# Will this change to a Trainium2 kernel pass its check?

The kernel runs 4 model parts in a row (lintf, samvit, mingru, tinystar) on the 8 cores of one Trainium2 chip. It is written with Tile and Bass and kept as a source tree under src/, which a build step joins into one file. The check builds it, runs it in the instruction-level simulator with the race detector on, and compares the outputs with a reference. The source before the change passes.

## The change

~~~diff
--- a/src/common/exchange.py
+++ b/src/common/exchange.py
@@ -30,7 +30,42 @@
     return _broadcast(p, name, every, mine, ready, repeat=pattern)
 def scatter(p, name, out, mine, ready, pattern="R p S f -> S p R f", **sizes):
     return _broadcast(p, name, out, mine, ready, rearrange=pattern, sizes=sizes or None)
-def swap(p, *sends):
+def probes(p, name, marks):
+    sems = [[p.tc.alloc_semaphore(f"{name}{i}_{r}", fresh=True) for r in range(8)] for i in range(len(marks))]
+    out = p.tc.alloc_semaphore(f"{name}_out", fresh=True)
+    buf = p.nc.dram_tensor("probe_" + name, [len(marks), 8, 64], p.t("ident").dtype)[:, :, :]
+    return sems, out, buf, marks
+def probe_arm(p, arm, pr):
+    sems, out, buf, marks = pr
+    pool = p.nc.gpsimd
+    rank = arm.logical % 8
+    here, there = (logical_to_physical_core_id(k) for k in (arm.logical, arm.logical - rank))
+    first, mask = CoreAddress.from_physical(there), get_dma_mask_from_physical(here, there)
+    n = bin(mask).count("1")
+    for i, m in enumerate(marks):
+        for x in flat(m):
+            pool.wait_ge(x.sem, x.count)
+        pool.remote_dma(buf[i, rank : rank + 1, :], p.t("ident")[0:1, 0:64], remote_sem=sems[i][rank], local_sem=out, pid=first.pnc, routing_id=first.rid, dma_engine_mask=mask)
+        for r in range(8):
+            add = (8 if r else 16) - (n if r == rank == 0 else 0)
+            if rank == 0 and r == 0:
+                add = 16 - n
+            elif rank == 0:
+                add = 0
+            else:
+                add = 16 if r == 0 else 8
+            if add:
+                pool.nop().then_inc(sems[i][r], add)
+        if n < 16:
+            pool.nop().then_inc(out, 16 - n)
+def probe_wait(p, pr, i, order):
+    sems, out, buf, marks = pr
+    for r in order:
+        p.nc.sync.wait_ge(sems[i][r], 16 if r == 0 else 8)
+def probe_end(p, pr):
+    sems, out, buf, marks = pr
+    p.foreign += [(out, 16 * len(marks), p.t("ident"))]
+def swap(p, *sends, probe=None):
     ends = [_semaphores(p, name) for name, *_ in sends]
     pool = p.nc.gpsimd
     for arm in pool.switch_core_id(n=CORES_PER_NODE):
@@ -39,6 +74,8 @@
             for m in flat(ready):
                 pool.wait_ge(m.sem, m.count)
             pool.remote_dma(theirs, mine, remote_sem=arrived, local_sem=sent, pid=peer.peer_pid, routing_id=peer.peer_routing_id, dma_engine_mask=peer.peer_dma_mask)
+        if probe:
+            probe_arm(p, arm, probe)
     n = bin(peer.peer_dma_mask).count("1")
     return [_track(p, arrived, n, theirs, sent, n, mine, ready) for (arrived, sent), (_, theirs, mine, ready) in zip(ends, sends)]
 def share(p, name, slots, mine, ready):
--- a/src/schedule.py
+++ b/src/schedule.py
@@ -62,9 +62,15 @@
             qk = s_attend.stage(p, l_mlp.output(p, 0, rows), lambda: rest.append(l_mlp.share(p, 1, side, parts[1])))
             folds = m_windows.prepare(p)
             mT = s_scores.stage(p, qk)
-            heads, others = exchange.swap(p, ("heads", t("s.other"), t("s.mT").rearrange("p j r -> p (j r)"), mT), rest[0])
+            p.stream.through("s.up2")
+            pr = exchange.probes(p, "pr", [mT, p.stream.mark("s.up1"), p.stream.mark("s.up2")])
+            heads, others = exchange.swap(p, ("heads", t("s.other"), t("s.mT").rearrange("p j r -> p (j r)"), mT), rest[0], probe=pr)
+            exchange.probe_wait(p, pr, 0, (0, 4, 1, 5, 2, 6, 3, 7))
             p.stream.through("m.wy", after=heads.ready)
             s_mlp.early(p, mT)
+            exchange.probe_wait(p, pr, 1, (0, 4, 1, 5, 2, 6, 3, 7))
+            exchange.probe_wait(p, pr, 2, (0, 4, 1, 5, 2, 6, 3, 7))
+            exchange.probe_end(p, pr)
             p.dve.after(heads.here)
             halves, tails = s_mlp.stage(p, heads)
             p.stream.through("t.kn1", after=halves.ready)
~~~

## Review

The diff adds probes, probe_arm, probe_wait and probe_end to src/common/exchange.py and gives swap a probe argument. How do swap, _semaphores and _track in that file count arrivals, and which increments reach a semaphore before the change?

~~~text
$ cat -n src/common/exchange.py | sed -n '1,80p'
1	from concourse.libnrt import CoreAddress, get_dma_mask_from_physical, logical_to_physical_core_id
2	from concourse.replica_groups import get_cc_xor_peer_info
3	from src.common.isa import GROUP
4	from src.common.lanes import Mark
5	CORES_PER_NODE = 128
6	TO_FIRST = 4 * 16 + 4 * 8
7	class Sent:
8	    def __init__(self, here, there, ready):
9	        self.here, self.there, self.ready = here, there, ready
10	def _semaphores(p, name):
11	    return [p.tc.alloc_semaphore(f"{name}_{end}", fresh=True) for end in ("in", "out")]
12	def _track(p, arrived, n, dst, sent, m, src, ready):
13	    p.foreign += [(arrived, n, dst), (sent, m, src)]
14	    return Sent(Mark(sent, m), Mark(arrived, n), flat(ready))
15	def flat(marks):
16	    if isinstance(marks, (list, tuple)):
17	        return [m for part in marks for m in flat(part)]
18	    return [] if marks is None else [marks]
19	def _broadcast(p, name, dst, src, ready, **how):
20	    arrived, sent = _semaphores(p, name)
21	    pool, last = p.nc.gpsimd, flat(ready)
22	    p.pool.after(last[:-1])
23	    if not p.entered:
24	        how["bir_kernel_barrier"], p.entered = GROUP, True
25	    trigger = pool.remote_dma_broadcast_einops(dst, src, remote_sem=arrived, local_sem=sent, **how)
26	    if last:
27	        trigger.wait_op(last[-1].sem, last[-1].count, "sem-ge")
28	    return _track(p, arrived, trigger.ins.remote_sem_inc(), dst, sent, pool.remote_dma_broadcast_local_sem_inc, src, ready)
29	def gather(p, name, every, mine, ready, pattern="R p f -> S p R f"):
30	    return _broadcast(p, name, every, mine, ready, repeat=pattern)
31	def scatter(p, name, out, mine, ready, pattern="R p S f -> S p R f", **sizes):
32	    return _broadcast(p, name, out, mine, ready, rearrange=pattern, sizes=sizes or None)
33	def swap(p, *sends):
34	    ends = [_semaphores(p, name) for name, *_ in sends]
35	    pool = p.nc.gpsimd
36	    for arm in pool.switch_core_id(n=CORES_PER_NODE):
37	        peer = get_cc_xor_peer_info(arm.logical, 4)
38	        for (arrived, sent), (_, theirs, mine, ready) in zip(ends, sends):
39	            for m in flat(ready):
40	                pool.wait_ge(m.sem, m.count)
41	            pool.remote_dma(theirs, mine, remote_sem=arrived, local_sem=sent, pid=peer.peer_pid, routing_id=peer.peer_routing_id, dma_engine_mask=peer.peer_dma_mask)
42	    n = bin(peer.peer_dma_mask).count("1")
43	    return [_track(p, arrived, n, theirs, sent, n, mine, ready) for (arrived, sent), (_, theirs, mine, ready) in zip(ends, sends)]
44	def share(p, name, slots, mine, ready):
45	    ends = [_semaphores(p, f"{name}{k}") for k in range(2)]
46	    pool, sent = p.nc.gpsimd, ends[0][1]
47	    for arm in pool.switch_core_id(n=CORES_PER_NODE):
48	        peer, self_ = get_cc_xor_peer_info(arm.logical, 4), CoreAddress.from_physical(logical_to_physical_core_id(arm.logical))
49	        slot = 1 - arm.logical % 8 // 4
50	        for m in flat(ready):
51	            pool.wait_ge(m.sem, m.count)
52	        for pid, rid, mask in ((peer.peer_pid, peer.peer_routing_id, peer.peer_dma_mask), (self_.pnc, self_.rid, 0xFFFF & ~peer.peer_dma_mask)):
53	            pool.remote_dma(slots[slot], mine, remote_sem=ends[slot][0], local_sem=sent, pid=pid, routing_id=rid, dma_engine_mask=mask)
54	    n = bin(peer.peer_dma_mask).count("1")
55	    p.foreign += [(ends[k][0], n, slots[k]) for k in range(2)] + [(sent, 16, mine)]
56	    return [Mark(end[0], n) for end in ends], Mark(sent, 16)
57	def to_first(p, name, pieces, ready):
58	    arrived, sent = _semaphores(p, name)
59	    pool = p.nc.gpsimd
60	    for arm in pool.switch_core_id(n=CORES_PER_NODE):
61	        rank = arm.logical % 8
62	        here, there = (logical_to_physical_core_id(k) for k in (arm.logical, arm.logical - rank))
63	        first, mask = CoreAddress.from_physical(there), get_dma_mask_from_physical(here, there)
64	        for m in flat(ready):
65	            pool.wait_ge(m.sem, m.count)
66	        for gathered, mine in pieces:
67	            pool.remote_dma(gathered[rank], mine(rank), remote_sem=arrived, local_sem=sent, pid=first.pnc, routing_id=first.rid, dma_engine_mask=mask)
68	        own = len(pieces) * bin(mask).count("1")
69	        if rank:
70	            pool.nop().then_inc(arrived, len(pieces) * TO_FIRST)
71	        if own < len(pieces) * 16:
72	            pool.nop().then_inc(sent, len(pieces) * 16 - own)
73	    for gathered, mine in pieces:
74	        p.foreign += [(arrived, len(pieces) * TO_FIRST, gathered), (sent, len(pieces) * 16, mine(0))]
75	    return Mark(sent, len(pieces) * 16)
~~~

Lines 1-80 of src/common/exchange.py show TO_FIRST as 4 arrivals of 16 plus 4 of 8, and swap counting popcount of the peer mask. Hazards to open from the diff: mask width per rank against waits of 8, semaphore supply, cross-core waits on sync. Which lines compute get_dma_mask_from_physical, named in the diff?

~~~text
$ grep -rnE 'get_dma_mask_from_physical|def logical_to_physical_core_id|def alloc_semaphore|fresh' lib/concourse
(library or docs, not printed)
~~~

Lines 1-80 of src/common/exchange.py also show that swap and to_first register their semaphores in p.foreign, while the diff registers for the probes the out semaphore and omits sems. From those names: where does src/ read foreign, and where are the stream methods through and mark and the tile ident set?

~~~text
$ grep -rnE 'foreign|def through|def mark|ident|nc\.sync|alloc_semaphore|class Stream|Stream\(' src
src/tinystar/query.py:14:    pool.tensor_copy(t("t.swap")[:, 0:64], t("ident")[:, 64:128])
src/tinystar/query.py:15:    pool.tensor_copy(t("t.swap")[:, 64:128], t("ident")[:, 0:64])
src/tinystar/query.py:64:            m = (lane if b == seqs[-1] else lane.quiet).matmul(out, t("ident")[:B, b : b + 1], t("t.vnew"), start=True, stop=True)
src/tinystar/total.py:6:    m = chain(p, out, [(t("ident")[:n, :n], t("t.shares")[:, r, :]) for r in range(8)], [shares.there, bank.free])
src/tinystar/attend.py:15:    ones = t("ident")[0:1, 0:1].to_broadcast([1, 128])
src/tinystar/attend.py:30:        k = (lane if j == 5 else lane.quiet).transpose(dst[:, j, :], t("t.pr")[:, g, j % 2, a : a + 128], t("ident"))
src/tinystar/attend.py:51:        k = (lane if g == 2 else lane.quiet).transpose(dst[:, 128 * g : 128 * g + 128], t("t.mix")[:, g, :], t("ident"))
src/tinystar/keys.py:11:            m = (lane if i == 2 else lane.quiet).transpose(dst[:, i * 128 : i * 128 + 128], src, t("ident"))
src/samvit/mlp.py:18:        steps = [(t("ident"), x[:, C.CHUNKS[c]]), bias_row(p, t("s.rows"), C.ROW_O, cols, 128)]
src/samvit/scores.py:29:        k = (lane if j == 2 else lane.quiet).transpose(dst[:, j, :], t("s.pr")[:, par, j, :], t("ident"))
src/schedule.py:46:            core = nc.sync.partition_id()
src/schedule.py:99:                p.foreign += [(m.sem, m.count, p.gathered[name]) for m in h2s.ready]
src/common/mm.py:13:    return (p.t("ident")[:n, i : i + 1].to_broadcast([n, rows]), stack[:n, cols])
src/common/mm.py:16:    return (stack[:n, cols], p.t("ident")[:n, i : i + 1].to_broadcast([n, rows]))
src/common/turn.py:6:    ident = p.t("ident")[:rows, :rows]
src/common/turn.py:12:            m = (lane if last else lane.quiet).transpose(dst[:, n * rows : (n + 1) * rows], src[:, s], ident)
src/common/warm.py:2:    ident = p.t("ident")
src/common/warm.py:3:    wide = ident.rearrange("p (a n) -> p a n", a=1).to_broadcast([128, 4, 128])
src/common/warm.py:7:        m = (lane if i == count - 1 else lane.quiet).matmul(out, ident, wide, start=True, stop=True)
src/common/outputs.py:3:    p.nc.sync.dma_start(out=long(out), in_=long(gathered))
src/common/stream.py:8:class Stream:
src/common/stream.py:11:        self.ring = [program.tc.alloc_semaphore(f"load{i}") for i in range(RING)]
src/common/stream.py:18:    def through(self, name, after=None):
src/common/stream.py:33:                self.nc.sync.wait_ge(mark.sem, mark.count)
src/common/stream.py:43:        if engine is self.nc.sync:
src/common/stream.py:52:            self.nc.sync.wait_ge(oldest.sem, oldest.count)
src/common/stream.py:54:    def mark(self, *names):
src/common/consts.py:6:    ("ident", (128, 128), BF16),
src/common/consts.py:15:    pool, ident, flip = p.pool, p.t("ident"), p.t("flip")
src/common/consts.py:16:    a = pool.memset(ident, 0.0)
src/common/consts.py:17:    p.ident_ready = pool.after(a).affine_select(ident, ident, [[-1, 128]], ALU.not_equal, 1.0, base=0, channel_multiplier=1)
src/common/vectors.py:36:        lane_ = p.pe.after(ready, p.ident_ready, p.bank[bank].free)
src/common/vectors.py:37:        m = (lane_ if i == len(todo) - 1 else lane_.quiet).transpose(dst[:, at : at + rows], stack[:, s], p.t("ident")[:rows, :rows])
src/common/thin.py:58:        m = (lane if k == tiles - 1 else lane.quiet).transpose(dst[:, tile(k)], src[:, k, :], p.t("ident"))
src/common/exchange.py:11:    return [p.tc.alloc_semaphore(f"{name}_{end}", fresh=True) for end in ("in", "out")]
src/common/exchange.py:13:    p.foreign += [(arrived, n, dst), (sent, m, src)]
src/common/exchange.py:55:    p.foreign += [(ends[k][0], n, slots[k]) for k in range(2)] + [(sent, 16, mine)]
src/common/exchange.py:74:        p.foreign += [(arrived, len(pieces) * TO_FIRST, gathered), (sent, len(pieces) * 16, mine(0))]
src/common/program.py:15:        self.lanes = {k: Lane(k, e, tc.alloc_semaphore("lane_" + k)) for k, e in engines.items()}
src/common/program.py:20:        self.stream = Stream(self)
(49 lines in all)
~~~

The two greps answered in part: lib/concourse/replica_groups.py line 18 imports get_dma_mask_from_physical and lib/concourse/tile_rust.pyi line 734 holds alloc_semaphore; the list for foreign was cut at 40 of 49 lines. Lines 8-54 of src/common/stream.py hold through and mark. What does sync issue and wait on there, and when do weight slots get reused?

~~~text
$ cat -n src/common/stream.py | sed -n '1,75p'
1	from src.common.isa import F32
2	from src.common.lanes import Mark
3	RING = 32
4	IN_FLIGHT = 4_000_000
5	class Batch:
6	    def __init__(self, name, loads, queue="sync"):
7	        self.name, self.loads, self.queue = name, loads, queue
8	class Stream:
9	    def __init__(self, program):
10	        self.nc = program.nc
11	        self.ring = [program.tc.alloc_semaphore(f"load{i}") for i in range(RING)]
12	        self.order, self.issued, self.parked = [], 0, {}
13	        self.begin()
14	    def begin(self):
15	        self.count, self.live, self.done, self.flying = [0] * RING, {}, [], []
16	    def add(self, batches):
17	        self.order += batches
18	    def through(self, name, after=None):
19	        self.hold(after)
20	        while True:
21	            batch = self.order.pop(0)
22	            self.issue(batch)
23	            if batch.name == name:
24	                return
25	    def park(self, batches):
26	        self.parked |= {b.name: b for b in batches}
27	    def unpark(self, *names):
28	        for name in names:
29	            self.issue(self.parked.pop(name))
30	    def hold(self, marks):
31	        for mark in marks if isinstance(marks, list) else [marks]:
32	            if mark is not None:
33	                self.nc.sync.wait_ge(mark.sem, mark.count)
34	    def issue(self, batch):
35	        self.live[batch.name] = self.load(batch.loads, getattr(self.nc, batch.queue))
36	    def load(self, loads, engine):
37	        slot = self.issued % RING
38	        self.issued += 1
39	        if self.count[slot]:
40	            engine.wait_ge(self.ring[slot], self.count[slot])
41	        self.count[slot] += 16 * len(loads)
42	        mark = Mark(self.ring[slot], self.count[slot])
43	        if engine is self.nc.sync:
44	            self.make_room(sum(size_of(dst) for dst, _ in loads), mark)
45	        for dst, src in loads:
46	            engine.dma_start(out=dst, in_=src).then_inc(self.ring[slot], 16)
47	        self.done += [(mark, dst) for dst, _ in loads]
48	        return mark
49	    def make_room(self, size, mark):
50	        while self.flying and sum(n for n, _ in self.flying) + size > IN_FLIGHT:
51	            _, oldest = self.flying.pop(0)
52	            self.nc.sync.wait_ge(oldest.sem, oldest.count)
53	        self.flying.append((size, mark))
54	    def mark(self, *names):
55	        return [self.live.get(n) for n in names]
56	    def finish(self, done):
57	        for mark, ap in self.done:
58	            t = ap.tensor
59	            done.setdefault((mark.sem, mark.count), []).append(t[tuple(slice(None) for _ in t.shape)])
60	def size_of(ap):
61	    n = 4 if ap.dtype == F32 else 2
62	    for k in ap.shape:
63	        n *= k
64	    return n
~~~

Lines 18-53 of src/common/stream.py show that through pops batches in order up to the named one, waits on nc.sync for after, and make_room waits only on older loads; when the bytes of a weight tile are reused is not shown there. From the diff's hunk in src/schedule.py: which batches stand in which order?

~~~text
$ cat -n src/schedule.py | sed -n '28,107p'
28	PLAN = [*consts.PLAN, *slots.PLAN, *l_plan.PLAN, *s_plan.PLAN, *m_plan.PLAN, *t_plan.PLAN]
29	def fill(p, core):
30	    s_small, s_weights = s_loads.batches(p, core)
31	    m_small, gates, m_wo, m_mlp_weights = m_loads.batches(p)
32	    t_small, keys, values, t_first, t_late = t_loads.batches(p, core)
33	    for small in (s_small, m_small, t_small):
34	        p.stream.park(small)
35	    for batches in (s_weights, gates, keys, m_wo, m_mlp_weights, t_first, values, t_late):
36	        p.stream.add(batches)
37	def run(tc, ins, outs):
38	    with ExitStack() as stack, tc.manual_schedule():
39	        p = Program(tc, ins, outs, PLAN, stack)
40	        t, nc = p.t, p.nc
41	        p.stream.add(l_loads.batches(p))
42	        side = nc.vector.snap(nc.vector.partition_id() // 4)
43	        p.gathered = slots.gathered(p)
44	        with p.section("stack"):
45	            p.stream.through("l.rows2")
46	            core = nc.sync.partition_id()
47	            fill(p, core)
48	            norm.roots(p)
49	            consts.make(p)
50	            nc.gpsimd.remote_dma_hostgen_rebase()
51	            k, mine = l_attend.stage(p)
52	            q, states = l_mix.summed(p, mine)
53	            s_attend.empty(p)
54	            p.stream.unpark("s.vec", "s.rows")
55	            p.stream.through("l.down1", after=states.ready)
56	            parts = l_mlp.stage(p, l_mix.stage(p, k, q, states), lambda: s_attend.ahead(p), lambda: s_attend.prepare(p))
57	            norm.roots(p)
58	            p.dve.after(states.here)
59	            (rows,) = exchange.swap(p, l_mlp.share(p, 0, side, parts[0]))
60	            p.stream.through("s.up1", after=rows.ready)
61	            rest = []
62	            qk = s_attend.stage(p, l_mlp.output(p, 0, rows), lambda: rest.append(l_mlp.share(p, 1, side, parts[1])))
63	            folds = m_windows.prepare(p)
64	            mT = s_scores.stage(p, qk)
65	            heads, others = exchange.swap(p, ("heads", t("s.other"), t("s.mT").rearrange("p j r -> p (j r)"), mT), rest[0])
66	            p.stream.through("m.wy", after=heads.ready)
67	            s_mlp.early(p, mT)
68	            p.dve.after(heads.here)
69	            halves, tails = s_mlp.stage(p, heads)
70	            p.stream.through("t.kn1", after=halves.ready)
71	            ready = m_windows.ahead(p)
72	            piece = m_windows.stage(p, folds, ready, halves.there)
73	            p.act.engine.preload_act_table(FN.Silu)
74	            pieces = exchange.gather(p, "pieces", t("m.pieces"), t("m.piece").rearrange("p k r -> p (k r)"), piece)
75	            p.stream.through("m.wo1", after=[pieces.here, rows.here, others.here])
76	            y0 = l_mlp.output(p, 1, others)
77	            y1 = m_windows.rows(p, tails.there)
78	            t_query.ahead(p)
79	            p.dve.after(p.stream.mark("t.vec")).tensor_scalar(t("t.eighth"), t("t.rows")[0:2, :], 0.125, None, ALU.mult)
80	            t_keys.turn(p, range(0, 5), (4, 5, 6, 7))
81	            warm.spin(p, 1, 2)
82	            g = m_scan.stage(p, pieces, ready)
83	            norm.roots(p)
84	            trail = exchange.scatter(p, "trail", t("m.gT"), t("m.g"), g)
85	            p.stream.through("t.down", after=trail.ready)
86	            own = lambda rank: t("l.y")[:, 1 - rank // 4, :]
87	            exchange.to_first(p, "y0", [(slots.by_rank(p.gathered["y0"]), own)], y0)
88	            m_mlp.early(p, y1)
89	            t_keys.turn(p, range(5, 12), (3, 4, 5, 6))
90	            warm.spin(p, 1, 1)
91	            y2 = m_mlp.stage(p, trail)
92	            t_query.prepare(p, pieces.here)
93	            q, k, hT = t_query.stage(p, y2)
94	            outs = [(slots.by_fours(p.gathered[name]), lambda rank, name=name: t("m." + name)) for name in ("y1", "y2")]
95	            mT = t_attend.stage(p, q, k, hT, lambda: exchange.to_first(p, "y1y2", outs, [y1, m_mlp.output(p)]))
96	            h2 = t_mlp.project(p, mT)
97	            h2s = exchange.gather(p, "h2s", t("t.h2s"), t("t.h2T").rearrange("p k r -> p (k r)"), h2)
98	            for name in ("y1", "y2"):
99	                p.foreign += [(m.sem, m.count, p.gathered[name]) for m in h2s.ready]
100	            t_mlp.rows(p)
101	            warm.spin(p, 6, 2)
102	            part = t_mlp.stage(p, h2s)
103	            shares = exchange.scatter(p, "shares", t("t.shares"), t("t.part"), part, "R p (S c) -> S p R c")
104	            exchange.gather(p, "all", t("t.all"), t("t.y"), t_total.stage(p, shares))
105	        with tc.If(core == 0):
106	            outputs.copy(p, p.outs[0], p.gathered["y0"], 8)
107	            outputs.copy(p, p.outs[1], p.gathered["y1"], 4)
~~~

Lines 59-66 of src/schedule.py show that loads up to m.wy were held on heads.ready, that is mT; the diff issues those up to s.up2 before that hold, behind rows.ready of line 60. Slots may be shared there. Which lines place s.up2 and its target tiles?

~~~text
$ grep -rnE 'up2|up1|"s\.up|s\.mT|m\.wy|PLAN|s\.pr"|s\.down|s\.wo' src/samvit
src/samvit/mlp.py:19:        steps += [(t("s.mT")[:, k, :], t("s.own")[:, k, cols], mT) for k in range(3)]
src/samvit/mlp.py:49:    hid = up_gelu(p, t("s.hid"), t("s.h2T"), t("s.up"), t("s.cols"), C.BIAS_UP, (1, 7, 0), h2, [p.stream.mark("s.up0", "s.up1", "s.up2")] * 3, units=hidden(12), order=ORDER)
src/samvit/mlp.py:54:        steps += [(t("s.hid")[:, j, :], t("s.down")[:, j, C.COLS[c]], hid[j], p.stream.mark(f"s.down{j // 4}")) for j in range(12)]
src/samvit/plan.py:4:PLAN = [
src/samvit/plan.py:19:        ("s.up", (128, 6, 1536), BF16),
src/samvit/plan.py:20:        ("s.down", (128, 12, 768), BF16),
src/samvit/plan.py:25:        ("s.mT", (128, 3, 128), BF16),
src/samvit/plan.py:33:        ("s.pr", (128, 2, 3, 128), BF16),
src/samvit/scores.py:16:    shifted, pr = t("s.shifted"), t("s.pr")
src/samvit/scores.py:29:        k = (lane if j == 2 else lane.quiet).transpose(dst[:, j, :], t("s.pr")[:, par, j, :], t("ident"))
src/samvit/scores.py:54:    p.bank[MIX].free = p.dve.after(marks[1], m).tensor_tensor(t("s.mT"), view(MIX), inverse, ALU.mult)
src/samvit/loads.py:23:        *[Batch(f"s.up{c}", pieces(t("s.up"), up, 2 * c, 2 * c + 2)) for c in range(3)],
src/samvit/loads.py:24:        *[Batch(f"s.down{c}", pieces(t("s.down"), down, 4 * c, 4 * c + 4, 2)) for c in range(3)],
~~~

src/samvit/loads.py line 23 loads s.up in three batches; s.up2 fills pieces 4 and 5 of the single tile s.up, shape (128, 6, 1536) at src/samvit/plan.py line 19. Addresses were not shown there. Which placement does src/samvit/plan.py give s.up, and which neighbours does it name?

~~~text
$ cat -n src/samvit/plan.py | sed -n '1,50p'
1	from src.common.arena import pack
2	from src.common.isa import BF16, F32
3	FIRST, A, M = "l_attend", "s_attend", "s_mlp"
4	PLAN = [
5	    *pack("const", 7360, (FIRST, M), [
6	        ("s.wide", (4, 768), BF16),
7	        ("s.tall", (6, 128), BF16),
8	        ("s.cols", (128, 66), F32),
9	        ("s.bup", (128, 12), BF16),
10	        ("s.rows", (3, 768), BF16),
11	        ("s.half", (3, 768), BF16),
12	    ]),
13	    *pack("w2", 0, (FIRST, M), [
14	        ("s.wq", (128, 6, 384), BF16),
15	        ("s.wk", (128, 6, 384), BF16),
16	        ("s.wv", (128, 6, 384), BF16),
17	        ("s.own", (128, 3, 768), BF16),
18	        ("s.far", (128, 3, 768), BF16),
19	        ("s.up", (128, 6, 1536), BF16),
20	        ("s.down", (128, 12, 768), BF16),
21	    ]),
22	    *pack("w4", 18432, (FIRST, A), [("s.hank", (128, 6, 224), BF16)]),
23	    *pack("act", 0, (A, M), [
24	        ("s.xn", (128, 768), BF16),
25	        ("s.mT", (128, 3, 128), BF16),
26	    ]),
27	    *pack("act", 4096, (A, M), [
28	        ("s.hT", (128, 6, 128), BF16),
29	        ("s.qT", (128, 3, 128), BF16),
30	        ("s.kT", (128, 3, 128), BF16),
31	        ("s.v", (128, 6, 64), BF16),
32	        ("s.top", (128, 2, 3), F32),
33	        ("s.pr", (128, 2, 3, 128), BF16),
34	        ("s.prT", (128, 2, 3, 128), BF16),
35	    ]),
36	    *pack("act", 11392, (A, A), [
37	        ("s.shifted", (128, 3, 128), F32),
38	        ("s.inverse", (128, 3, 128), F32),
39	    ]),
40	    *pack("act", 11392, (M, M), [
41	        ("s.xh", (128, 768), F32),
42	        ("s.h2T", (128, 6, 128), BF16),
43	        ("s.hid", (128, 12, 128), BF16),
44	        ("s.part", (128, 768), BF16),
45	    ]),
46	]
~~~

src/samvit/plan.py lines 13-21 give s.up a life from l_attend to s_mlp in w2; other tenants were not shown there, left open. The diff's waits total 16 + 7*8 = 72, against TO_FIRST 96 for the same senders, so some mask may exceed 8. How does the detector treat increments beyond a wait?

~~~text
$ grep -rnE '[Ss]emaphore[- ]race|SemaphoreRace|semaphore_race|different increments|ambiguous.*(wait|increment|semaphore)|unordered increment|def get_dma_mask_from_physical|satisf.*(increment|inc )' lib/concourse
(library or docs, not printed)
~~~

The grep pointed to lib/concourse/libnrt.py line 702 for the mask and to lib/concourse/race_detector.pyi line 42 for SemaphoreRace, with no rule on surplus increments in that list. From get_dma_mask_from_physical in the diff: how many engines does the mask give for a sender on core 1, 2 or 3 to core 0, and for cores 4 to 7?

~~~text
$ cat -n lib/concourse/libnrt.py | sed -n '660,735p'
(library or docs, not printed)
~~~

lib/concourse/libnrt.py lines 681-694 and 702-709 did not give the engine counts: the mask comes from the routing ids and the SE pair, core number halved, through a Rust Fabric rule. From get_dma_mask there: which stub or page states how many engines each SE pair gets?

~~~text
$ grep -rnE 'get_dma_mask\(|dma_mask.*(8|16) |(eight|16|8) (of the )?(SDMA|DMA) (engines|rings|queues)|same[- ]SE|SE-sibling|0x00ff|0xff00|0xFF00|0x00FF' lib/concourse
(library or docs, not printed)
~~~

The grep did not print the Rust rule but pointed to lib/concourse/replica_groups.py lines 574-596, on the masks of the HBM peer and of ring neighbours, and to lib/concourse/libnrt.py lines 526-530. From those: which core pairs get 16 engines and which get 8?

~~~text
$ cat -n lib/concourse/replica_groups.py | sed -n '548,612p'
(library or docs, not printed)
~~~

Lines 573-581 give a core's HBM peer, its partner on one SE of one chip with the lowest bit of pnc flipped (pnc 1 for pnc 0), the mask 0xFFFF, 16 engines; together with TO_FIRST, 4 senders of 16, at least three non-zero ranks likely bring 16 increments where probe_wait takes 8. The earlier grep pointed to lib/concourse/race_detector.pyi line 42. Does that file say when SemaphoreRace is raised?

~~~text
$ cat -n lib/concourse/race_detector.pyi | sed -n '1,80p'
(library or docs, not printed)
~~~

lib/concourse/race_detector.pyi line 42 declares SemaphoreRace without a rule for raising it, so that rule stays unread. The arrival counts weigh most: lines 6, 68-70 and 74 of src/common/exchange.py against the 8 that probe_wait takes for each non-zero rank. Which result does the check give for the changed kernel?

## Verdict

1. The change adds per-rank semaphores sems[i][r], a remote_dma from each rank to its group's first core, and sync waits of 16 for r = 0 and 8 otherwise.
2. In the source before it, to_first sends over the same masks but counts their sum on one semaphore. TO_FIRST (src/common/exchange.py line 6) is 4*16 + 4*8 = 96; the new waits sum to 16 + 7*8 = 72.
3. lib/concourse/replica_groups.py lines 573-581 give a core's HBM peer, its partner on one SE of one chip with the lowest bit of pnc flipped, all 16 engines. With TO_FIRST, three non-zero ranks likely bring 16 increments on the first core. The exact ranks were not read.
4. There a wait of 8 can be met by any 8 of 16 engine increments, and nothing orders the other 8 with it. The other cores add 16 by nop for r = 0 and 8 for the others. probe_end registers out alone, so no later wait in the diff covers the surplus. This weighs most; the detector's rule was not read.
5. s.up2 now loads before the hold on heads.ready. src/samvit/plan.py lines 13-21 give s.up a life from l_attend, in w2; other tenants were not read, so this stays open, weighed low.
6. Deadlock: through("s.up2") issues the loads before the marks are taken, and make_room waits on older loads (src/common/stream.py lines 49-53); pool's wait on mT is as before. Cross-core progress and semaphore supply stay open, weighed low.
7. Likely outcome: a semaphore race on the first core.

Forecast: semaphore race.

## The check

~~~text
tile_stack_lintf_samvit_mingru_tinystar.py: 46 modules, 1772 lines
E   concourse.bass_interp.WorkerRaceCondition: Worker process crashed during simulation: 1 (exit code 1)
E   Worker 1 raised bass_rust.SemaphoreRace: SP (I-6151) waits for semaphore $148 pr0_1 >= 8, which can be met part-way through core 1 (I-2025) (incremented it to 16): on hardware the wait may pass before all of it has landed.
1 failed
~~~

## Finding the cause

The check answered: sync waits for pr0_1 at 8 while I-2025 of core 1 raises it to 16. Lines 551-612 of lib/concourse/replica_groups.py left open which ranks bring 16. From crosses_d2d there and the two-mask functions in libnrt.py: where are the die boundary and the logical to physical map set?

~~~text
$ grep -rnE 'def crosses_d2d|def logical_to_physical_core_id|def dma_engine_bitmask|crosses_d2d\(|def get_dma_mask|die_flip|die-flip' lib/concourse
(library or docs, not printed)
~~~

The grep pointed to lib/concourse/libnrt.py line 543 for crosses_d2d, lines 533-538 for the two masks, and to line 27 of lib/concourse/libnrt_rust.pyi for the core map. What does lib/concourse/libnrt.py lines 485-560 set as the die boundary and as the mask across it?

~~~text
$ cat -n lib/concourse/libnrt.py | sed -n '484,560p'
(library or docs, not printed)
~~~

Lines 538-546 of lib/concourse/libnrt.py put, on TRN2 for LNC1, physical cores 0 to 3 on one die and 4 to 7 on the other, and list 8 engines with D2D connectivity on trn2. Logical core 0 may stand on either die. From the pointer to lib/concourse/libnrt_rust.pyi line 27: does the stub say how logical cores within a chip map?

~~~text
$ cat -n lib/concourse/libnrt_rust.pyi | sed -n '18,97p'
(library or docs, not printed)
~~~

The check named core 1's I-2025 and semaphore pr0_1. From the check message: does check.log print further lines on pr0_ semaphores, counts, masks or other workers that would show which ranks raise 16 and which raise 8?

~~~text
$ grep -rnE 'pr[0-2]_[0-7]|SemaphoreRace|Worker [0-9]|I-2025|I-6151|raised' check.log
17:Worker 1 failed:
30:bass_rust.SemaphoreRace: SP (I-6151) waits for semaphore $148 pr0_1 >= 8, which can be met part-way through core 1 (I-2025) (incremented it to 16): on hardware the wait may pass before all of it has landed.
45:E   Worker 1 raised bass_rust.SemaphoreRace: SP (I-6151) waits for semaphore $148 pr0_1 >= 8, which can be met part-way through core 1 (I-2025) (incremented it to 16): on hardware the wait may pass before all of it has landed.
~~~

The stub gives signatures without a core table; check.log lines 17, 30 and 45 name just worker 1 and pr0_1, so which other ranks bring 16 is still open. From p.foreign in src/common/exchange.py and line 20 of src/common/program.py in the Stream grep: how does the program use foreign?

~~~text
$ cat -n src/common/program.py | sed -n '1,75p'
1	from contextlib import contextmanager
2	from src.common.arena import Arena
3	from src.common.lanes import EPOCH, Lane
4	from src.common.stream import Stream
5	class Bank:
6	    def __init__(self, ap):
7	        self.ap, self.free = ap, None
8	class Program:
9	    def __init__(self, tc, ins, outs, plan, stack):
10	        self.tc, self.nc = tc, tc.nc
11	        nc = tc.nc
12	        self.ins = {k: v[tuple(slice(None) for _ in v.shape)] for k, v in ins.items()}
13	        self.outs = [v[:, :] for v in outs]
14	        engines = dict(pe=nc.tensor, act=nc.scalar, dve=nc.vector, pool=nc.gpsimd)
15	        self.lanes = {k: Lane(k, e, tc.alloc_semaphore("lane_" + k)) for k, e in engines.items()}
16	        self.pe, self.act, self.dve, self.pool = (self.lanes[k] for k in engines)
17	        self.arena = Arena(tc, plan, stack)
18	        self.pairs = self.arena.pairs
19	        self.bank = [Bank(self.pairs[i // 2][:, i % 2, :]) for i in range(8)]
20	        self.stream = Stream(self)
21	        self.entered = False
22	    def t(self, name):
23	        return self.arena.ap(name)
24	    @contextmanager
25	    def section(self, name):
26	        done = {}
27	        EPOCH[0] += 1
28	        with self.tc.tile_critical(name=name, done=done):
29	            for lane in self.lanes.values():
30	                lane.begin()
31	            for bank in self.bank:
32	                bank.free = None
33	            self.stream.begin()
34	            self.foreign = []
35	            yield
36	            self.stream.finish(done)
37	            for sem, count, ap in self.foreign:
38	                done.setdefault((sem, count), []).append(whole(ap))
39	            for lane in self.lanes.values():
40	                assert lane.covered, f"{name}: the last instructions of {lane.name} raise nothing"
41	                if lane.count:
42	                    done.setdefault((lane.sem, lane.count), []).extend(whole(a) for a in lane.touched.values())
43	def whole(ap):
44	    t = ap.tensor
45	    return t[tuple(slice(None) for _ in t.shape)]
~~~

Lines 24-42 of src/common/program.py show that the foreign pairs are collected into done, the dict given to tile_critical; those lines raise no semaphore. From the open question on dies in lib/concourse/libnrt.py: do the pages on the chip state which logical cores of a chip share a die?

~~~text
$ grep -rnE '[Cc]ores? 0.{0,6}3|[Ss]ame die|other die|across (the )?die|cross-die|d2d|D2D|_ULTRA_NC_XOR|XOR' docs
(library or docs, not printed)
~~~

The grep in docs pointed to docs/trainium-docs/runtime-core-ids.md line 133, on die flipping; which logical cores share a die was not stated there. What do lines 95-145 give as the logical to physical rule within a chip, for logical cores 0 to 7?

~~~text
$ cat -n docs/trainium-docs/runtime-core-ids.md | sed -n '90,150p'
(library or docs, not printed)
~~~

Lines 114 and 133 of docs/trainium-docs/runtime-core-ids.md did not print the core table, so the logical cores that share a die are still only likely ranks 0 to 3, from TO_FIRST and the half-width peer at distance 4. Does raising the waits and top-ups of those ranks to 16 pass the check?

SP (I-6151) waits for pr0_1 >= 8 on the first core, while one remote_dma of core 1 (I-2025) raises it to 16. probe_arm sends over the mask of the two cores, likely 16 engines here that add one each, and probe_wait can be met after 8 of the 16. The change set this off in probe_wait with 16 if r == 0 else 8, which gives 16 to rank 0 alone; the top-up in probe_arm copies that count on the other cores. TO_FIRST in src/common/exchange.py, 4*16 + 4*8, holds four senders of 16, likely ranks 0 to 3 on the die of the first core, and four of 8 across the die boundary.

~~~diff
--- a/src/common/exchange.py
+++ b/src/common/exchange.py
@@ -53,7 +53,7 @@
             elif rank == 0:
                 add = 0
             else:
-                add = 16 if r == 0 else 8
+                add = 16 if r < 4 else 8
             if add:
                 pool.nop().then_inc(sems[i][r], add)
         if n < 16:
@@ -61,7 +61,7 @@
 def probe_wait(p, pr, i, order):
     sems, out, buf, marks = pr
     for r in order:
-        p.nc.sync.wait_ge(sems[i][r], 16 if r == 0 else 8)
+        p.nc.sync.wait_ge(sems[i][r], 16 if r < 4 else 8)
 def probe_end(p, pr):
     sems, out, buf, marks = pr
     p.foreign += [(out, 16 * len(marks), p.t("ident"))]
~~~

The check likely passes. Each sems[i][r] should then reach its wait value just when the whole send, or the whole nop top-up, has landed: 16 for ranks 0 to 3 and 8 for ranks 4 to 7. The remaining risk is a rank below 4 on the other die, which would likely leave sync stuck.

~~~text
tile_stack_lintf_samvit_mingru_tinystar.py: 46 modules, 1772 lines
Relative error of output 0 in the simulator: 3.418e-03
Relative error of output 1 in the simulator: 4.466e-03
Relative error of output 2 in the simulator: 5.445e-03
Relative error of output 3 in the simulator: 6.453e-03
1 passed
~~~

The fix was run again with one part left out at a time (lines of the changed kernel):
- src/common/exchange.py:56: needed; without it: E   concourse.bass_interp.DeadlockException: Deadlock detected!
- src/common/exchange.py:64: needed; without it: E   concourse.bass_interp.WorkerRaceCondition: Worker process crashed during simulation: 1 (exit code 1)

## Why

In src/common/exchange.py, probe_wait made sync wait for 8 on the semaphore of each non-zero rank, while core 1's increment (I-2025) took pr0_1 to 16. The check reported a SemaphoreRace: the wait of SP (I-6151) could be met part-way through that increment. The message names pr0_1 alone. With wait and nop top-up both at 16 for ranks 1 to 3, and at 8 for ranks 4 to 7, the check passed. Without the new wait (line 64) a WorkerRaceCondition came; without the new top-up (line 56), a deadlock. Ranks 1 to 3 were changed together, so the runs do not isolate them from one another. In these runs a wait below what one remote send added to its semaphore failed, and waits for the whole amount, matched by nops on the cores where that send does not arrive, held.

Read before the verdict: src/common/exchange.py:1-80, src/common/stream.py:1-75, src/schedule.py:28-107, src/samvit/plan.py:1-50, lib/concourse/libnrt.py:660-735, lib/concourse/replica_groups.py:548-612, lib/concourse/race_detector.pyi:1-80.
